# Will this change to a Trainium2 kernel pass its check?

The kernel runs 3 model parts in a row (lintf, moonenc, read2) on the 8 cores of one Trainium2 chip. It is written with Tile and Bass and kept as a source tree under src/, which a build step joins into one file. The check builds it, runs it in the instruction-level simulator with the race detector on, and compares the outputs with a reference. The source before the change passes.

## The change

~~~diff
--- a/src/moonenc/attend.py
+++ b/src/moonenc/attend.py
@@ -3,25 +3,24 @@
 from src.moonenc import config as C
 def heads(K, l):
     pe, act, dve, M, T = K.pe, K.act, K.dve, K.m, K.mm
-    x = M.qkvA
+    x, pe0 = M.qkvA, l * C.PE_B
     pe.wait_ge(T.land_qkv[l], 16)
-    k0, k1, q = (banks.half(K.pairs, n)[:52] for n in (4, 5, 6))
-    for n, out in enumerate((k0, k1)):
-        mm.turn(pe, K.c.ident, [(out[:, i * P : (i + 1) * P], x[:, 3 * n + i, 52:104]) for i in range(3)]).then_inc(T.peB, 1)
-    mm.turn(pe, K.c.ident, [(q[:, i * P : (i + 1) * P], x[:, i, 0:52]) for i in range(6)]).then_inc(T.peB, 1)
-    dve.wait_ge(T.peB, l * C.PE_B + 1)
-    dve.tensor_copy(M.kT[:52, :384], k0[:, :384]).then_inc(T.dvB, 1)
-    act.wait_ge(T.peB, l * C.PE_B + 2)
+    k0, k1, q0, q1 = (banks.half(K.pairs, n)[:52] for n in (4, 5, 7, 6))
+    for out, tiles, cols in ((k0, range(3), slice(52, 104)), (k1, range(3, 6), slice(52, 104)), (q0, range(1), slice(0, 52)), (q1, range(1, 6), slice(0, 52))):
+        pairs = [(out[:, n * P : (n + 1) * P], x[:, i, cols]) for n, i in enumerate(tiles)]
+        mm.turn(pe, K.c.ident, pairs).then_inc(T.peB, 1)
+    act.wait_ge(T.peB, pe0 + 2)
     act.activation(M.kT[:52, 384:], k1[:, :384], AF.Copy).then_inc(T.acB, 1)
-    dve.wait_ge(T.peB, l * C.PE_B + 3)
-    dve.tensor_copy(M.qT[:52], q[:, :768]).then_inc(T.dvB, 1)
+    for n, (dst, src) in enumerate(((M.kT[:52, :384], k0[:, :384]), (M.qT[:52, :P], q0[:, :P]), (M.qT[:52, P:], q1[:, : 5 * P]))):
+        dve.wait_ge(T.peB, pe0 + (1, 3, 4)[n])
+        dve.tensor_copy(dst, src).then_inc(T.dvB, 1)
 def moved(l, i):
     on_act = sum(t <= i for t in C.ON_ACT)
     return l * len(C.ON_ACT) + on_act, l * (6 - len(C.ON_ACT)) + i + 1 - on_act
 def scores(K, l, i):
     pe, M, T = K.pe, K.m, K.mm
-    if i == 0:
-        pe.wait_ge(T.dvB, l * C.DV_B + 2)
+    if i < 2:
+        pe.wait_ge(T.dvB, l * C.DV_B + 2 + i)
         pe.wait_ge(T.acB, l * C.AC_B + 1)
     if i >= 2:
         pe.wait_ge(T.ex, 6 * l + i - 1)
@@ -71,10 +70,10 @@
     dve.wait_ge(T.ex, 6 * l + 6)
     dve.reciprocal(M.rs[:], M.rs[:]).then_inc(T.dvB, 1)
     dve.wait_ge(T.va, 6 * l + 6)
-    dve.wait_ge(T.dvB, l * C.DV_B + 3)
+    dve.wait_ge(T.dvB, l * C.DV_B + 4)
     out = banks.bank(K.pairs, 6)[:, :312].rearrange("p (i e) -> p i e", e=52)
     dve.tensor_tensor(M.mix[:], out, M.rs[:].unsqueeze(2).to_broadcast([P, 6, 52]), OP.mult).then_inc(T.dvB, 1)
-    pool.wait_ge(T.dvB, l * C.DV_B + 4)
+    pool.wait_ge(T.dvB, l * C.DV_B + 5)
     exchange.scatter(pool, M.mixA[:], M.mix[:], T.land_mix[l], getattr(T, f"out_mix{l}"), "R (S r) i e -> S (i r) R e", r=16)
 def run(K, l):
     def spin(count):
--- a/src/moonenc/config.py
+++ b/src/moonenc/config.py
@@ -7,6 +7,6 @@
 GAIN, VEC = 32, 32
 ROW = 64
 PE_A, AC_A, DV_A, PO_A = 5, 5, 12, 1
-PE_B, AC_B, DV_B = 3, 1, 4
+PE_B, AC_B, DV_B = 4, 1, 5
 PE_C, AC_C, DV_C, PO_C = 8, 5, 9, 1
 
--- a/src/moonenc/program.py
+++ b/src/moonenc/program.py
@@ -34,21 +34,23 @@
         project.turn_by_position(K, l)
         if l == 0:
             late.window(K, LC.LATE_WINDOWS[1])
+            spin(4, 5)
             late.send(K, 0)
             late.wait_all(K, K.pe, LC.LATE_WINDOWS[1].stop)
         else:
             fill.window(K, WINDOWS[2])
+            spin(4, 2)
             fill.wait_all(K, K.pe, WINDOWS[2].stop)
         attend.run(K, l)
         if l == 0:
             late.window(K, LC.LATE_WINDOWS[2])
-            mlp.merge(K, l, lambda: late.window(K, LC.LATE_WINDOWS[3]))
+            mlp.merge(K, l, lambda: (late.window(K, LC.LATE_WINDOWS[3]), spin(5, 3)))
             late.send(K, 1)
             late.wait_all(K, K.pe, 12)
         else:
             fill.window(K, WINDOWS[3])
             late.total(K, 1)
-            mlp.merge(K, l, lambda: (fill.window(K, WINDOWS[4]), K.pe.wait_ge(K.lm.y, 3)))
+            mlp.merge(K, l, lambda: (fill.window(K, WINDOWS[4]), spin(4, 2), K.pe.wait_ge(K.lm.y, 3)))
             fill.wait_all(K, K.pe, WINDOWS[4].stop)
         mlp.hidden(K, l)
         mlp.second(K, l)
--- a/src/read2/program.py
+++ b/src/read2/program.py
@@ -1,9 +1,11 @@
+from src.common import banks, warm
 from src.read2 import combine, fill, mlp, readout
 from src.read2.config import WINDOWS
 def enter(K):
     K.dve.wait_ge(K.mm.dvC, 18)
     mlp.enter(K)
     fill.window(K, WINDOWS[5])
+    warm.spin(K.pe, K.c.ident, banks.bank(K.pairs, 4), 5)
     mlp.hidden(K)
     mlp.partial(K)
     fill.window(K, WINDOWS[6])
~~~

## Review

The diff splits the query transposes in heads into banks 7 and 6, raises PE_B and DV_B, and adds spin calls. This look asks what the rest of src/moonenc/attend.py does with T.dvB, T.peB, the halves and banks of K.pairs, and what spin is there.

~~~text
$ cat -n src/moonenc/attend.py | sed -n '1,80p'
1	from src.common import banks, exchange, mm, softmax, warm
2	from src.common.names import AF, OP, P
3	from src.moonenc import config as C
4	def heads(K, l):
5	    pe, act, dve, M, T = K.pe, K.act, K.dve, K.m, K.mm
6	    x = M.qkvA
7	    pe.wait_ge(T.land_qkv[l], 16)
8	    k0, k1, q = (banks.half(K.pairs, n)[:52] for n in (4, 5, 6))
9	    for n, out in enumerate((k0, k1)):
10	        mm.turn(pe, K.c.ident, [(out[:, i * P : (i + 1) * P], x[:, 3 * n + i, 52:104]) for i in range(3)]).then_inc(T.peB, 1)
11	    mm.turn(pe, K.c.ident, [(q[:, i * P : (i + 1) * P], x[:, i, 0:52]) for i in range(6)]).then_inc(T.peB, 1)
12	    dve.wait_ge(T.peB, l * C.PE_B + 1)
13	    dve.tensor_copy(M.kT[:52, :384], k0[:, :384]).then_inc(T.dvB, 1)
14	    act.wait_ge(T.peB, l * C.PE_B + 2)
15	    act.activation(M.kT[:52, 384:], k1[:, :384], AF.Copy).then_inc(T.acB, 1)
16	    dve.wait_ge(T.peB, l * C.PE_B + 3)
17	    dve.tensor_copy(M.qT[:52], q[:, :768]).then_inc(T.dvB, 1)
18	def moved(l, i):
19	    on_act = sum(t <= i for t in C.ON_ACT)
20	    return l * len(C.ON_ACT) + on_act, l * (6 - len(C.ON_ACT)) + i + 1 - on_act
21	def scores(K, l, i):
22	    pe, M, T = K.pe, K.m, K.mm
23	    if i == 0:
24	        pe.wait_ge(T.dvB, l * C.DV_B + 2)
25	        pe.wait_ge(T.acB, l * C.AC_B + 1)
26	    if i >= 2:
27	        pe.wait_ge(T.ex, 6 * l + i - 1)
28	    for n in range(2):
29	        out = K.pairs[i % 2][:, n, :384]
30	        last = pe.matmul(out, M.qT[:, i * P : (i + 1) * P], M.kT[:, n * 384 : (n + 1) * 384], start=True, stop=True)
31	    last.then_inc(T.sc, 1)
32	def row_max(K, l, i):
33	    K.dve.wait_ge(K.mm.sc, 6 * l + i + 1)
34	    softmax.minus_max(K.dve, K.m.nm[:, i : i + 1], K.pairs[i % 2][:, :, :384]).then_inc(K.mm.mx, 1)
35	def weights(K, l, i):
36	    act, M, T = K.act, K.m, K.mm
37	    act.wait_ge(T.mx, 6 * l + i + 1)
38	    if i >= 2:
39	        act.wait_ge(T.tn, 6 * l + i - 1)
40	    pr = M.pr[:, i % 2, :].rearrange("p (n k) -> p n k", n=2)
41	    softmax.exps(act, pr, K.pairs[i % 2][:, :, :384], M.nm[:, i : i + 1], M.rs[:, i : i + 1]).then_inc(T.ex, 1)
42	def turned(K, l, i):
43	    pe, T = K.pe, K.mm
44	    pe.wait_ge(T.ex, 6 * l + i + 1)
45	    if i >= 2:
46	        a, d = moved(l, i - 2)
47	        pe.wait_ge(T.eva, a)
48	        pe.wait_ge(T.evd, d)
49	    out = banks.half(K.pairs, 4 + i % 2)
50	    pr = K.m.pr[:, i % 2, :]
51	    mm.turn(pe, K.c.ident, [(out[:, t * P : (t + 1) * P], pr[:, t * P : (t + 1) * P]) for t in range(6)]).then_inc(T.tn, 1)
52	def out_of_psum(K, l, i):
53	    T, src, dst = K.mm, banks.half(K.pairs, 4 + i % 2)[:, :768], K.m.pT[:, i % 2].rearrange("p t q -> p (t q)")
54	    engine = K.act if i in C.ON_ACT else K.dve
55	    engine.wait_ge(T.tn, 6 * l + i + 1)
56	    if i >= 2:
57	        engine.wait_ge(T.va, 6 * l + i - 1)
58	    if i in C.ON_ACT:
59	        K.act.activation(dst, src, AF.Copy).then_inc(T.eva, 1)
60	    else:
61	        K.dve.tensor_copy(dst, src).then_inc(T.evd, 1)
62	def values(K, l, i):
63	    pe, M, T = K.pe, K.m, K.mm
64	    a, d = moved(l, i)
65	    pe.wait_ge(T.eva, a)
66	    pe.wait_ge(T.evd, d)
67	    out = banks.bank(K.pairs, 6)[:, i * 52 : (i + 1) * 52]
68	    mm.chain(pe, out, [(M.pT[:, i % 2, t, :], M.qkvA[:, t, 104:156]) for t in range(6)]).then_inc(T.va, 1)
69	def divided(K, l):
70	    dve, pool, M, T = K.dve, K.pool, K.m, K.mm
71	    dve.wait_ge(T.ex, 6 * l + 6)
72	    dve.reciprocal(M.rs[:], M.rs[:]).then_inc(T.dvB, 1)
73	    dve.wait_ge(T.va, 6 * l + 6)
74	    dve.wait_ge(T.dvB, l * C.DV_B + 3)
75	    out = banks.bank(K.pairs, 6)[:, :312].rearrange("p (i e) -> p i e", e=52)
76	    dve.tensor_tensor(M.mix[:], out, M.rs[:].unsqueeze(2).to_broadcast([P, 6, 52]), OP.mult).then_inc(T.dvB, 1)
77	    pool.wait_ge(T.dvB, l * C.DV_B + 4)
78	    exchange.scatter(pool, M.mixA[:], M.mix[:], T.land_mix[l], getattr(T, f"out_mix{l}"), "R (S r) i e -> S (i r) R e", r=16)
79	def run(K, l):
80	    def spin(count):
~~~

The lines show heads writes halves 4 to 6, scores waits on T.dvB only at i equal to 0, and run at line 79 starts with a nested spin. This look asks in which order run issues scores, turned, values and spin, and which bank its spin writes.

~~~text
$ cat -n src/moonenc/attend.py | sed -n '79,120p'
79	def run(K, l):
80	    def spin(count):
81	        warm.spin(K.pe, K.c.ident, banks.bank(K.pairs, 7), count)
82	    heads(K, l)
83	    spin(1)
84	    for i in range(2):
85	        scores(K, l, i)
86	        row_max(K, l, i)
87	    spin(3)
88	    for i in range(C.TILES):
89	        weights(K, l, i)
90	        if i and i - 1 in C.ON_ACT:
91	            out_of_psum(K, l, i - 1)
92	        if i + 2 < C.TILES:
93	            scores(K, l, i + 2)
94	            row_max(K, l, i + 2)
95	        turned(K, l, i)
96	        if i not in C.ON_ACT:
97	            out_of_psum(K, l, i)
98	        if i:
99	            values(K, l, i - 1)
100	    values(K, l, C.TILES - 1)
101	    divided(K, l)
102	    K.act.preload_act_table(AF.Gelu_apprx_tanh)
~~~

The diff calls warm.spin, banks.bank and banks.half, all imported from src/common. This look asks where src/common defines spin, bank and half, and where spin is used across src.

~~~text
$ grep -rnE 'def (spin|bank|half|turn|chain)\b|spin\(|psum|pairs *=' src
src/common/mm.py:1:def chain(pe, out, pairs, start=True, stop=True):
src/common/mm.py:2:    pairs = list(pairs)
src/common/mm.py:6:def turn(pe, ident, pairs):
src/common/warm.py:2:def spin(pe, ident, bank, count):
src/common/banks.py:3:    return [nc.alloc_psum_tensor(f"pair{k}", [P, 2, 512], F32) for k in range(4)]
src/common/banks.py:4:def bank(pairs, k):
src/common/banks.py:6:def half(pairs, k):
src/common/vectors.py:2:def turn(pe, c, psum, at, n, width, blocks):
src/common/vectors.py:6:        out = psum[: width // blocks, j * step : j * step + n]
src/common/vectors.py:9:def out(act, cols, psum, n, blocks):
src/common/vectors.py:11:    src = psum[:, : blocks * step].rearrange("p (j v) -> p j v", v=step)[:, :, :n]
src/moonenc/mlp.py:20:    warm.spin(pe, K.c.ident, banks.bank(K.pairs, 6), 1)
src/moonenc/mlp.py:34:    warm.spin(pe, K.c.ident, banks.bank(K.pairs, 6), 1)
src/moonenc/mlp.py:41:            pairs = []
src/moonenc/normed.py:23:        pairs = [(bank[: C.KP, b * C.OWN : (b + 1) * C.OWN], x[:, 2 * n + b, :]) for b in range(2)]
src/moonenc/attend.py:52:def out_of_psum(K, l, i):
src/moonenc/attend.py:80:    def spin(count):
src/moonenc/attend.py:81:        warm.spin(K.pe, K.c.ident, banks.bank(K.pairs, 7), count)
src/moonenc/attend.py:83:    spin(1)
src/moonenc/attend.py:87:    spin(3)
src/moonenc/attend.py:91:            out_of_psum(K, l, i - 1)
src/moonenc/attend.py:97:            out_of_psum(K, l, i)
src/moonenc/program.py:15:    def spin(bank, count):
src/moonenc/program.py:16:        warm.spin(K.pe, K.c.ident, banks.bank(K.pairs, bank), count)
src/moonenc/program.py:30:            spin(4, 3)
src/moonenc/program.py:32:        spin(4, 2)
src/read2/fill.py:17:            pairs = [(out[:, t * P : (t + 1) * P], R.tab[:, g * C.TILES + t, b * P : (b + 1) * P]) for t in range(C.TILES)]
src/read2/fill.py:19:            pairs = [(out[64 * (t // 4) : 64 * (t // 4) + 64, (t % 4) * P : (t % 4 + 1) * P], R.tab[:, g * C.TILES + t, 512:]) for t in range(C.TILES)]
src/lintf/norm1.py:10:    psum = banks.half(K.pairs, 3)
src/lintf/norm1.py:11:    vectors.turn(pe, c, psum, C.VEC, 4, C.D, 8).then_inc(K.vec, 1)
src/lintf/norm1.py:13:    vectors.out(act, c.cols[:, :32], psum, 4, 8).then_inc(K.vec, 1)
src/lintf/mix.py:19:    spin(3)
src/lintf/mix.py:58:    spin(2)
src/lintf/mix.py:78:        spin(2)
src/lintf/mlp.py:65:    pairs = [(K.c.pick[:, 80 - 16 * i : 176 - 16 * i], L.got[:, i, : C.NEXT]) for i in range(i0, i0 + n)]
src/lintf/merge.py:14:        pairs = [(c.ident[:96, :96], L.xo[:, at]), (c.ones[0:1, :96], c.rows[C.ROW_O : C.ROW_O + 1, at])]
src/lintf/late.py:33:        pairs = [(c.ones[row, :96], c.rows[row, at])] + [(c.pick[:, 80 - 16 * i : 176 - 16 * i], L.got[:, i, at]) for i in range(6)]
src/lintf/program.py:16:    def spin(bank, count):
src/lintf/program.py:17:        warm.spin(K.pe, K.c.ident, banks.bank(K.pairs, bank), count)
src/lintf/program.py:19:    spin(4, 8)
(48 lines in all)
~~~

Run calls heads, then spin at line 83 on bank 7 with no wait printed between, and the changed heads puts q0 in half 7. The grep points to banks.py lines 4 to 6 and warm.py line 2. This look asks which bytes bank and half cover.

~~~text
$ cat -n src/common/banks.py | sed -n '1,12p'
1	from src.common.names import BF, F32, P
2	def place(nc):
3	    return [nc.alloc_psum_tensor(f"pair{k}", [P, 2, 512], F32) for k in range(4)]
4	def bank(pairs, k):
5	    return pairs[k // 2][:, k % 2, :]
6	def half(pairs, k):
7	    return pairs[k // 2][:, k % 2, :].bitcast(BF)
~~~

The earlier grep put spin at line 2 of src/common/warm.py, and heads at line 82 of attend.py is followed by spin at line 83 on bank 7. This look asks which columns and partitions of its bank spin writes, and whether it waits.

~~~text
$ cat -n src/common/warm.py | sed -n '1,12p'
1	from src.common.names import P
2	def spin(pe, ident, bank, count):
3	    out = bank.rearrange("p (n c) -> p n c", c=P)
4	    rhs = ident[:].unsqueeze(1).to_broadcast([P, 4, P])
5	    for _ in range(count):
6	        pe.matmul(out, ident[:], rhs, start=True, stop=True)
~~~

The grep put a spin helper at lines 15 and 16 of src/moonenc/program.py and calls of it on bank 4 at lines 30 and 32. The diff adds more on banks 4 and 5. This look asks what precedes and follows each added spin.

~~~text
$ cat -n src/moonenc/program.py | sed -n '1,65p'
1	from src.common import banks, warm
2	from src.lintf import config as LC
3	from src.lintf import late
4	from src.moonenc import attend, mlp, normed, project
5	from src.moonenc import config as C
6	from src.read2 import fill
7	from src.read2.config import WINDOWS
8	def prepare(K):
9	    K.pool.memset(K.m.hM[96:, 3, :], 1.0).then_inc(K.mm.vec, 1)
10	    for n, t in enumerate((K.m.qT, K.m.kT)):
11	        K.pool.wait_ge(K.mm.vec, 3 + n)
12	        K.pool.memset(t[:], 0.0).then_inc(K.mm.vec, 1)
13	def run(K):
14	    M, T = K.m, K.mm
15	    def spin(bank, count):
16	        warm.spin(K.pe, K.c.ident, banks.bank(K.pairs, bank), count)
17	    for n, sends in (("ready", 1), ("mix", 1), ("h", 4), ("p", 4)):
18	        K.pool.wait_ge(getattr(K.lm, "out_" + n), 16 * sends)
19	    K.pool.sem_inc(T.vec, 1)
20	    for e in (K.pe, K.act, K.dve):
21	        e.wait_ge(T.vec, 6)
22	    fill.wait_all(K, K.pe, WINDOWS[0].stop)
23	    for l in range(2):
24	        K.dve.wait_ge(K.lm.y if l == 0 else T.dvC, 1 if l == 0 else C.DV_C)
25	        normed.rows(K, M.x0 if l == 0 else M.x[:], T.dvA, T.poA, l * C.PO_A, l * C.DV_A)
26	        if l == 0:
27	            late.window(K, LC.LATE_WINDOWS[0])
28	        else:
29	            fill.window(K, WINDOWS[1])
30	            spin(4, 3)
31	        normed.turned(K, M.hT, C.GAIN + 2 * l, 0, T.peA, T.acA, T.dvA, l * C.PE_A, l * C.AC_A, l * C.DV_A)
32	        spin(4, 2)
33	        project.sums(K, l)
34	        project.turn_by_position(K, l)
35	        if l == 0:
36	            late.window(K, LC.LATE_WINDOWS[1])
37	            late.send(K, 0)
38	            late.wait_all(K, K.pe, LC.LATE_WINDOWS[1].stop)
39	        else:
40	            fill.window(K, WINDOWS[2])
41	            fill.wait_all(K, K.pe, WINDOWS[2].stop)
42	        attend.run(K, l)
43	        if l == 0:
44	            late.window(K, LC.LATE_WINDOWS[2])
45	            mlp.merge(K, l, lambda: late.window(K, LC.LATE_WINDOWS[3]))
46	            late.send(K, 1)
47	            late.wait_all(K, K.pe, 12)
48	        else:
49	            fill.window(K, WINDOWS[3])
50	            late.total(K, 1)
51	            mlp.merge(K, l, lambda: (fill.window(K, WINDOWS[4]), K.pe.wait_ge(K.lm.y, 3)))
52	            fill.wait_all(K, K.pe, WINDOWS[4].stop)
53	        mlp.hidden(K, l)
54	        mlp.second(K, l)
~~~

Lines 2 to 6 of warm.py show spin waits on nothing and writes all columns of its bank; banks.py lines 4 to 7 put half 7 on the same bytes as bank 7. Hazard one: spin at attend.py line 83 against the DVE read of q0. Hazard two: counts of T.dvB and T.peB. Hazard three: added spins on banks 4 and 5. Who else touches these counts?

~~~text
$ grep -rnE '\b(peB|dvB|acB|PE_B|DV_B|AC_B)\b' src
src/moonenc/config.py:10:PE_B, AC_B, DV_B = 3, 1, 4
src/moonenc/plan.py:35:NAMES = ("peA", "acA", "dvA", "poA", "peB", "acB", "dvB", "sc", "mx", "ex", "tn", "evd", "eva", "va", "peC", "acC", "dvC", "poC", "vec")
src/moonenc/attend.py:10:        mm.turn(pe, K.c.ident, [(out[:, i * P : (i + 1) * P], x[:, 3 * n + i, 52:104]) for i in range(3)]).then_inc(T.peB, 1)
src/moonenc/attend.py:11:    mm.turn(pe, K.c.ident, [(q[:, i * P : (i + 1) * P], x[:, i, 0:52]) for i in range(6)]).then_inc(T.peB, 1)
src/moonenc/attend.py:12:    dve.wait_ge(T.peB, l * C.PE_B + 1)
src/moonenc/attend.py:13:    dve.tensor_copy(M.kT[:52, :384], k0[:, :384]).then_inc(T.dvB, 1)
src/moonenc/attend.py:14:    act.wait_ge(T.peB, l * C.PE_B + 2)
src/moonenc/attend.py:15:    act.activation(M.kT[:52, 384:], k1[:, :384], AF.Copy).then_inc(T.acB, 1)
src/moonenc/attend.py:16:    dve.wait_ge(T.peB, l * C.PE_B + 3)
src/moonenc/attend.py:17:    dve.tensor_copy(M.qT[:52], q[:, :768]).then_inc(T.dvB, 1)
src/moonenc/attend.py:24:        pe.wait_ge(T.dvB, l * C.DV_B + 2)
src/moonenc/attend.py:25:        pe.wait_ge(T.acB, l * C.AC_B + 1)
src/moonenc/attend.py:72:    dve.reciprocal(M.rs[:], M.rs[:]).then_inc(T.dvB, 1)
src/moonenc/attend.py:74:    dve.wait_ge(T.dvB, l * C.DV_B + 3)
src/moonenc/attend.py:76:    dve.tensor_tensor(M.mix[:], out, M.rs[:].unsqueeze(2).to_broadcast([P, 6, 52]), OP.mult).then_inc(T.dvB, 1)
src/moonenc/attend.py:77:    pool.wait_ge(T.dvB, l * C.DV_B + 4)
~~~

The diff shows added spins on bank 4 after windows, before attend.run and inside merge, and on bank 5 inside the layer 0 merge. For hazard three, this look asks which code under src reaches a bank, a half or a pair of K.pairs, so that live readers of banks 4 and 5 can be found.

~~~text
$ grep -rnE 'banks\.(bank|half)\(|pairs\[|K\.pairs' src
src/schedule.py:23:    K.pairs, K.ring, K.c = banks.place(nc), stream.ring(tc), Consts(nc)
src/schedule.py:51:    both = [K.c.ident, K.r.h2A, K.r.tab, K.r.tabT, K.r.tab4, *K.pairs]
src/schedule.py:52:    return [t[:] for t in found + K.pairs], [t[:] for t in own + both if t is not K.r.finA]
src/common/banks.py:5:    return pairs[k // 2][:, k % 2, :]
src/common/banks.py:7:    return pairs[k // 2][:, k % 2, :].bitcast(BF)
src/moonenc/mlp.py:15:    out = banks.half(K.pairs, 0)
src/moonenc/mlp.py:20:    warm.spin(pe, K.c.ident, banks.bank(K.pairs, 6), 1)
src/moonenc/mlp.py:22:    acc = banks.bank(K.pairs, 1)[: C.OWN, : C.D]
src/moonenc/mlp.py:34:    warm.spin(pe, K.c.ident, banks.bank(K.pairs, 6), 1)
src/moonenc/mlp.py:39:        acc = banks.bank(K.pairs, 4 + g)
src/moonenc/mlp.py:54:    acc = banks.bank(K.pairs, 0)[: C.OWN, : C.D]
src/moonenc/project.py:19:        mm.chain(pe, banks.bank(K.pairs, 2 + n)[: C.OWN, : C.D], [(M.hT[:, b, :], M.w[name][:, b, :]) for b in range(C.KB)]).then_inc(T.peA, 1)
src/moonenc/project.py:23:    qk = K.pairs[1][: C.OWN, :, : C.D].rearrange("p t (h e) -> p t h e", e=C.E)
src/moonenc/project.py:27:    v = banks.bank(K.pairs, 4)[: C.OWN, : C.D].rearrange("p (h e) -> p h e", e=C.E)
src/moonenc/normed.py:22:        bank = banks.half(K.pairs, 2 * pair + n)
src/moonenc/normed.py:26:        bank = banks.half(K.pairs, 2 * pair + n)
src/moonenc/attend.py:8:    k0, k1, q = (banks.half(K.pairs, n)[:52] for n in (4, 5, 6))
src/moonenc/attend.py:29:        out = K.pairs[i % 2][:, n, :384]
src/moonenc/attend.py:34:    softmax.minus_max(K.dve, K.m.nm[:, i : i + 1], K.pairs[i % 2][:, :, :384]).then_inc(K.mm.mx, 1)
src/moonenc/attend.py:41:    softmax.exps(act, pr, K.pairs[i % 2][:, :, :384], M.nm[:, i : i + 1], M.rs[:, i : i + 1]).then_inc(T.ex, 1)
src/moonenc/attend.py:49:    out = banks.half(K.pairs, 4 + i % 2)
src/moonenc/attend.py:53:    T, src, dst = K.mm, banks.half(K.pairs, 4 + i % 2)[:, :768], K.m.pT[:, i % 2].rearrange("p t q -> p (t q)")
src/moonenc/attend.py:67:    out = banks.bank(K.pairs, 6)[:, i * 52 : (i + 1) * 52]
src/moonenc/attend.py:75:    out = banks.bank(K.pairs, 6)[:, :312].rearrange("p (i e) -> p i e", e=52)
src/moonenc/attend.py:81:        warm.spin(K.pe, K.c.ident, banks.bank(K.pairs, 7), count)
src/moonenc/program.py:16:        warm.spin(K.pe, K.c.ident, banks.bank(K.pairs, bank), count)
src/read2/readout.py:7:    a, b = (banks.half(K.pairs, n) for n in (2, 3))
src/read2/readout.py:23:    out = [K.pairs[g % 2][:, n, :] for n in range(2)]
src/read2/readout.py:34:    softmax.minus_max(dve, out[:, g : g + 1], K.pairs[g % 2][:]).then_inc(T.mx, 1)
src/read2/readout.py:44:    softmax.exps(act, pr, K.pairs[g % 2][:], R.nm[:, g : g + 1], R.gs[:, g : g + 1]).then_inc(T.ex, 1)
src/read2/readout.py:52:    out = banks.half(K.pairs, 4 + g % 2)
src/read2/readout.py:63:    out = K.pairs[3][:, :, : C.HALF]
src/read2/mlp.py:37:    turned = [banks.half(K.pairs, n)[: C.KP, :384] for n in range(2)]
src/read2/mlp.py:48:    acc = banks.bank(K.pairs, 2)
src/read2/mlp.py:58:    out = banks.half(K.pairs, 3)[: C.KP, :256]
src/read2/mlp.py:68:        acc = banks.bank(K.pairs, 4 + n)[:, : C.HALF]
src/read2/mlp.py:80:    R, z = K.r, K.pairs[0][: C.OWN, :, : C.HALF]
src/read2/mlp.py:87:    z = K.pairs[0][: C.OWN, :, : C.HALF]
src/read2/fill.py:15:        out = banks.half(K.pairs, C.FILL[u][0])
src/read2/fill.py:27:        src = banks.half(K.pairs, C.FILL[u][0])
(73 lines in all)
~~~

The K.pairs tensors come from nc.alloc_psum_tensor at banks.py line 3. For hazard one, whether anything but the printed semaphores orders two engines on such a tensor decides the outcome. This look asks what docs says of alloc_psum_tensor and of automatic ordering or races.

~~~text
$ grep -rnE 'alloc_psum_tensor|[Rr]ace|raw tensor|automatic(ally)? (order|sync|depend|wait)' docs
(library or docs, not printed)
~~~

Waits on and increments of T.peB and T.dvB occur in attend.py alone, answering hazard two. The pairs grep listed users of banks 4 and 5, also fill.py lines 15 and 27. The pairs grep also listed src/schedule.py lines 51 and 52 for K.pairs. Does schedule.py place this code where anything orders engines beyond the printed semaphores?

~~~text
$ cat -n src/schedule.py | sed -n '10,75p'
10	from src.moonenc import loads as moonenc_loads
11	from src.moonenc import program as moonenc
12	from src.moonenc.plan import Marks as MoonencMarks
13	from src.moonenc.plan import Plan as MoonencPlan
14	from src.read2 import fill
15	from src.read2 import loads as read2_loads
16	from src.read2 import program as read2
17	from src.read2.config import FILL
18	from src.read2.plan import Marks as Read2Marks
19	from src.read2.plan import Plan as Read2Plan
20	def setup(tc, ins):
21	    nc = tc.nc
22	    K = SimpleNamespace(tc=tc, nc=nc, pe=nc.tensor, act=nc.scalar, dve=nc.vector, pool=nc.gpsimd, sp=nc.sync)
23	    K.pairs, K.ring, K.c = banks.place(nc), stream.ring(tc), Consts(nc)
24	    K.made, K.vec, K.end, K.end2, K.gone, K.gone2 = (tc.alloc_semaphore(n) for n in ("made", "vec", "end", "end2", "gone", "gone2"))
25	    K.l, K.lm = LintfPlan(nc), LintfMarks(tc)
26	    K.m, K.mm = MoonencPlan(nc, K.l.y), MoonencMarks(tc)
27	    K.r, K.rm = Read2Plan(nc, K.m.y), Read2Marks(tc)
28	    K.ins = {n: {k[len(n) + 1 :]: v for k, v in ins.items() if k.startswith(n + "_")} for n in ("lintf", "moonenc", "read2")}
29	    return K
30	def weights(K):
31	    loads = lintf_loads.loads(K.l, K.c, K.ins["lintf"]) | moonenc_loads.loads(K.m, K.c, K.ins["moonenc"]) | read2_loads.loads(K.r, K.ins["read2"])
32	    stream.run(K.act, K, order.EARLY, order.N, loads)
33	    stream.run(K.sp, K, order.FIRST, order.N, loads)
34	    pid = K.sp.partition_id()
35	    loads |= lintf_loads.own(K.l, K.ins["lintf"], pid) | moonenc_loads.own(K.c, K.ins["moonenc"], pid)
36	    stream.run(K.sp, K, order.OWN + order.REST, order.N, loads)
37	def spread_results(K, y0, y1):
38	    K.pool.wait_ge(K.rm.land_h2, 16)
39	    exchange.gather(K.pool, y0[:, :, :], K.l.y[:], K.rm.land_y0, K.rm.sent, "R p f -> S R p f")
40	    exchange.gather(K.pool, y1[:, :, :], K.m.y[:], K.rm.land_y1, K.rm.sent, "R p f -> S R p f")
41	    K.sp.wait_ge(K.rm.land_y0, 16)
42	    K.sp.wait_ge(K.rm.land_y1, 16)
43	    K.sp.sem_inc(K.gone, 1)
44	def placed(K):
45	    own = [getattr(K.r, n) for n in K.r.READOUT]
46	    found = []
47	    for plan in (K.c, K.l, K.m, K.r):
48	        for v in vars(plan).values():
49	            found += v if isinstance(v, list) else list(v.values()) if isinstance(v, dict) else [v]
50	    found = [t for t in found if hasattr(t, "alloc_name") and all(t is not o for o in own)]
51	    both = [K.c.ident, K.r.h2A, K.r.tab, K.r.tabT, K.r.tab4, *K.pairs]
52	    return [t[:] for t in found + K.pairs], [t[:] for t in own + both if t is not K.r.finA]
53	def run(tc, ins, outs):
54	    K = setup(tc, ins)
55	    nc = tc.nc
56	    y = [nc.dram_tensor(f"y{n}_all", [8, 96, width], BF) for n, width in ((0, 1024), (1, 416))]
57	    layers, readout_only = placed(K)
58	    with tc.tile_critical(name="layers", done={(K.end, 1): layers, (K.gone, 1): [t[:, :, :] for t in y]}):
59	        K.act.preload_act_table(AF.Exp)
60	        weights(K)
61	        lintf.run(K)
62	        moonenc.run(K)
63	        read2.enter(K)
64	        spread_results(K, *y)
65	        fill.wait_all(K, K.pool, len(FILL))
66	        K.pool.sem_inc(K.end, 1)
67	    for n in range(2):
68	        nc.sync.dma_start(outs[n].rearrange("(i s r) c -> s i r c", s=8, r=16), y[n][:, :, :].rearrange("s (i r) c -> s i r c", r=16))
69	    tc.no_sync_barrier()
70	    with tc.tile_critical(name="readout", done={(K.end2, 1): readout_only, (K.gone2, 1): [K.r.finA[:]]}):
71	        read2.leave(K)
72	        K.sp.wait_ge(K.rm.land_fin, 16)
73	        K.sp.sem_inc(K.gone2, 1)
74	        for n in ("qkv0", "qkv1", "mix0", "mix1"):
75	            K.pool.wait_ge(getattr(K.mm, "out_" + n), 16)
~~~

Line 58 of schedule.py opens tc.tile_critical, and line 62 runs moonenc inside it, so the answer rests on whether such a section leaves ordering to the written waits. SKILL.md line 168 in docs pointed to the critical-sections part of 02-tile.md. For hazard one, what do docs say of waits inside tile_critical?

~~~text
$ grep -rnE 'tile_critical|[Cc]ritical section' docs/trainium-docs/programming-models/02-tile.md
(library or docs, not printed)
~~~

For hazard three, the pairs grep put project.py line 27 on bank 4, and program.py lines 34 to 37 run project.turn_by_position shortly before the added spin(4, 5). This look asks who reads that bank 4 tile and whether PE waits for the read.

~~~text
$ cat -n src/moonenc/project.py | sed -n '1,50p'
1	from src.common import banks, exchange, mm
2	from src.common.names import AF, OP
3	from src.common.stream import RING
4	from src.moonenc import config as C
5	from src.order import N
6	def tables(K):
7	    pool, c, M = K.pool, K.c, K.mm
8	    for n in ("cos", "sin"):
9	        pool.wait_ge(K.ring[N["m." + n] % RING], 16 * (N["m." + n] // RING + 1))
10	    pool.tensor_scalar(c.turn[:, 0], c.turn_raw[:], C.SCALE, None, OP.mult).then_inc(M.vec, 1)
11	    pool.tensor_copy(c.turn[:, 1], c.turn_raw[:]).then_inc(M.vec, 1)
12	def sums(K, l):
13	    pe, M, T = K.pe, K.m, K.mm
14	    pe.wait_ge(T.dvA, l * C.DV_A + 6)
15	    pe.wait_ge(T.acA, l * C.AC_A + 2)
16	    for n, name in enumerate("qkv"):
17	        load = N[f"m.w{name}{l}"]
18	        pe.wait_ge(K.ring[load % RING], 16 * (load // RING + 1))
19	        mm.chain(pe, banks.bank(K.pairs, 2 + n)[: C.OWN, : C.D], [(M.hT[:, b, :], M.w[name][:, b, :]) for b in range(C.KB)]).then_inc(T.peA, 1)
20	def turn_by_position(K, l):
21	    act, dve, pool, M, T = K.act, K.dve, K.pool, K.m, K.mm
22	    pe0, ac0, dv0 = l * C.PE_A, l * C.AC_A, l * C.DV_A
23	    qk = K.pairs[1][: C.OWN, :, : C.D].rearrange("p t (h e) -> p t h e", e=C.E)
24	    for n in range(2):
25	        act.wait_ge(T.peA, pe0 + 3 + n)
26	        act.activation(M.qkv[:, :, n, 32:], qk[:, n, :, 32:], AF.Copy, scale=C.SCALE if n == 0 else 1.0).then_inc(T.acA, 1)
27	    v = banks.bank(K.pairs, 4)[: C.OWN, : C.D].rearrange("p (h e) -> p h e", e=C.E)
28	    act.wait_ge(T.peA, pe0 + 5)
29	    act.activation(M.qkv[:, :, 2, :], v, AF.Copy).then_inc(T.acA, 1)
30	    src = qk[:, :, :, :32].rearrange("p t h (m two) -> p two t h m", two=2)
31	    dst = M.qkv[:, :, 0:2, :32].rearrange("p h t (m two) -> p two t h m", two=2)
32	    cos, sin = (K.c.turn[:, :, n, :].unsqueeze(2).to_broadcast([C.OWN, 2, 8, 16]) for n in range(2))
33	    dve.wait_ge(T.vec, 2)
34	    dve.wait_ge(T.acA, ac0 + 4)
35	    for n, (part, table) in enumerate(((0, cos), (1, sin), (1, cos), (0, sin))):
36	        dve.tensor_tensor(M.tmp[:, n], src[:, part], table, OP.mult).then_inc(T.dvA, 1)
37	    for n, op in enumerate((OP.subtract, OP.add)):
38	        dve.wait_ge(T.dvA, dv0 + 8 + 2 * n)
39	        dve.tensor_tensor(dst[:, n], M.tmp[:, 2 * n], M.tmp[:, 2 * n + 1], op).then_inc(T.dvA, 1)
40	    pool.wait_ge(T.dvA, dv0 + 12)
41	    pool.wait_ge(T.acA, ac0 + 5)
42	    src = M.qkv[:].rearrange("p h t e -> p h (t e)")
43	    exchange.scatter(pool, M.qkvA[:], src, T.land_qkv[l], getattr(T, f"out_qkv{l}"), "R (i r) S c -> S (R r) i c", r=16)
~~~

By line 118 of 02-tile.md, Tile itself does not order the instructions of a tile_critical body against each other, which closes hazard one as firing. In project.py, line 29 has ACT read bank 4, which line 19 fills; the printed lines show no PE wait on that read before the added spin(4, 5), so hazard three stays open. The check is to show whether the race on bank 7 is reported.

## Verdict

1. The change moves the first query transpose, q0, from half 6 to half 7, gives it its own T.peB increment and DVE copy, and adds spins on banks 4 and 5.
2. Before, attend.py line 8 used halves 4, 5 and 6. The spin at line 83 wrote bank 7, which heads did not use. banks.py lines 4 to 7 place half 7 on the same bytes as bank 7.
3. Now PE issues q0, q1 and then, right after heads in run, spin(1). warm.py lines 2 to 6 contain no wait and write all columns and partitions of bank 7. DVE waits for the third T.peB increment and then copies q0 into M.qT. The first PE wait on T.dvB comes later, in scores (line 85 onward). Nothing therefore orders the spin after the DVE read. schedule.py lines 58 and 62 run this code in a tile_critical body, whose instructions Tile does not order against each other. This hazard fires, and spin can replace q0.
4. Counts: T.peB and T.dvB occur in attend.py alone outside plan.py. Four turns match PE_B = 4; three copies, the reciprocal and the product match DV_B = 5. Waits 4 and 5 match, so this hazard is closed.
5. The added spins: project.py line 29 reads bank 4 on ACT. The wait before spin(4, 5), and the readers around the other added spins, were not read. This stays open, and likely adds a race at most.
6. The spin has no wait, so it adds no deadlock. The bank 7 race weighs most.

Forecast: data race.

## The check

~~~text
tile_stack_lintf_moonenc_read2.py: 41 modules, 1648 lines
E   concourse.bass_interp.WorkerRaceCondition: Worker process crashed during simulation: 1 (exit code 1), 2 (exit code 1), 3 (exit code 1), 4 (exit code 1), 5 (exit code 1), 6 (exit code 1), 7 (exit code 1), 8 (exit code 1)
E   Worker 1 raised bass_rust.PsumBankConflict: PSUM bank conflict (core 0): PE WRITE(pair3) and the earlier DVE READ(pair3) both use PSUM bank 7, partitions 0-31, and nothing orders them: the earlier instruction is DVE instruction #85 and engine PE is only synchronized with DVE instructions through #83. Two engines may not access one 2048-byte PSUM bank within the same 32-partition quadrant at the same time, reads included and whether or not their bytes overlap (here partitions 0-51 on DVE and 0-127 on PE): the bank is one single-ported RAM per partition and the hardware does not arbitrate. On trn2 the NEFF runs to completion and NRT reports TRAINIUM_NC_ERROR_TYPE_PSUM_COLLISION (NRT_EXEC_COMPLETED_WITH_ERR, code 1004), a colliding read can return corrupted data and a colliding Activation or DVE write is mostly dropped; measured for every pairing of a PE write, an Activation read or write and a DVE read or write in one block, clean across quadrants and across banks. Order the two with a semaphore wait, or put them on different banks. (neuron-cc's scheduler fences such pairs, in a pa
E   Prior Instruction I-1321 : DVE TensorCopy wait:S[m_peB]>=3 out=[dt.bfloat16@timed_kernel/m_qT_151_set:[[768, 52], [1, 128]]] in=[dt.bfloat16@pair3_set+1024:[[2048, 52], [1, 128]]]  update:S[m_dvB]++1 layer=timed_kernel
E   Current Instruction I-1324 :  PE Matmult out=[dt.float32@pair3_set+512:[[1024, 128], [1, 512]]] in=[dt.bfloat16@timed_kernel/c_ident_94_set:[[128, 128], [0, 4], [1, 128]], dt.bfloat16@timed_kernel/c_ident_94_set:[[128, 128], [1, 128]]] start_tensor_calc=True stop_tensor_calc=True tile_size=(128, 128) tile_position=(0, 0)  layer=timed_kernel
E   Prior READ AP: PhysicalAccessPattern(ap=[[2048, 52], [1, 128]], offset=1024, dtype=dt.bfloat16, dynamic_ap_info=None, memref='pair3', memsetref='pair3_set', shape_register=None, bass_ap=None)
E   Current WRITE AP: PhysicalAccessPattern(ap=[[1024, 128], [1, 512]], offset=512, dtype=dt.float32, dynamic_ap_info=None, memref='pair3', memsetref='pair3_set', shape_register=None, bass_ap=None)
E   Prior Instruction Traceback:
E     File "test_sim_stack_lintf_moonenc_read2.py", line 1161, in test_tile_stack_lintf_moonenc_read2
E       _rtest()
E     File "test_sim_stack_lintf_moonenc_read2.py", line 867, in test_tile_stack_lintf_moonenc_read2
E       _ret = tile_stack_lintf_moonenc_read2_kernel(tc, ins, outs)
E     File "src/main.py:12, in tile_stack_lintf_moonenc_read2_kernel
E       schedule__run(tc, ins, outs)
E     File "src/schedule.py:62, in schedule__run
E       moonenc_program__run(K)
E     File "src/moonenc/program.py:44, in moonenc_program__run
E       moonenc_attend__run(K, l)
E     File "src/moonenc/attend.py:81, in moonenc_attend__run
E       moonenc_attend__heads(K, l)
E     File "src/moonenc/attend.py:16, in moonenc_attend__heads
E       dve.tensor_copy(dst, src).then_inc(T.dvB, 1)
E   Current Instruction Traceback:
E     File "test_sim_stack_lintf_moonenc_read2.py", line 1161, in test_tile_stack_lintf_moonenc_read2
E       _rtest()
E     File "test_sim_stack_lintf_moonenc_read2.py", line 867, in test_tile_stack_lintf_moonenc_read2
E       _ret = tile_stack_lintf_moonenc_read2_kernel(tc, ins, outs)
E     File "src/main.py:12, in tile_stack_lintf_moonenc_read2_kernel
E       schedule__run(tc, ins, outs)
E     File "src/schedule.py:62, in schedule__run
E       moonenc_program__run(K)
E     File "src/moonenc/program.py:44, in moonenc_program__run
E       moonenc_attend__run(K, l)
E     File "src/moonenc/attend.py:82, in moonenc_attend__run
E       spin(1)
E     File "src/moonenc/attend.py:80, in spin
E       common_warm__spin(K.pe, K.c.ident, common_banks__bank(K.pairs, 7), count)
E     File "src/common/warm.py:6, in common_warm__spin
E       pe.matmul(out, ident[:], rhs, start=True, stop=True)
E   (The other workers' errors are in this exception's `raised`, and on stderr.)
1 failed
~~~

## Finding the cause

The check names a DVE read of q0 in bank 7 and the spin of attend.py line 82 as unordered. A cure could place q0 in a bank that scores(0) overwrites only after T.dvB reaches 2. The pairs grep put normed.py lines 22 and 26 on halves of a pair. This look asks which pair it uses and which counts cover its reads.

~~~text
$ cat -n src/moonenc/normed.py | sed -n '1,45p'
1	from src.common import banks, mm, norm
2	from src.common.names import AF, OP
3	from src.moonenc import config as C
4	def rows(K, x, dv, po, po0, dv0, meanwhile=None):
5	    dve, pool, M = K.dve, K.pool, K.m
6	    var = M.mv[:, 1:2]
7	    norm.moments(dve, M.st, x, C.D).then_inc(dv, 1)
8	    dve.wait_ge(dv, dv0 + 1)
9	    dve.bn_aggr(M.mv[:], M.st[:]).then_inc(dv, 1)
10	    dve.wait_ge(dv, dv0 + 2)
11	    dve.tensor_scalar(var, var, C.EPS, None, OP.add).then_inc(dv, 1)
12	    pool.wait_ge(dv, dv0 + 3)
13	    norm.inverse(pool, M.rstd[:], var, K.c.half[: C.OWN]).then_inc(po, 1)
14	    if meanwhile:
15	        meanwhile()
16	    dve.wait_ge(po, po0 + 1)
17	    norm.center(dve, M.xh[:], x, M.mv[:, 0:1], M.rstd[:]).then_inc(dv, 1)
18	def turned(K, out, gain, pair, pe, ac, dv, pe0, ac0, dv0):
19	    x = K.m.xh[:].rearrange("p (c b) -> p b c", b=4)
20	    K.pe.wait_ge(dv, dv0 + 4)
21	    for n in range(2):
22	        bank = banks.half(K.pairs, 2 * pair + n)
23	        pairs = [(bank[: C.KP, b * C.OWN : (b + 1) * C.OWN], x[:, 2 * n + b, :]) for b in range(2)]
24	        mm.turn(K.pe, K.c.ident, pairs).then_inc(pe, 1)
25	    for n, engine, mark in ((0, K.dve, dv), (1, K.act, ac)):
26	        bank = banks.half(K.pairs, 2 * pair + n)
27	        engine.wait_ge(pe, pe0 + n + 1)
28	        for b in range(2):
29	            src, dst = bank[: C.KP, b * C.OWN : (b + 1) * C.OWN], out[: C.KP, 2 * n + b, :]
30	            at = gain + 4 * (2 * n + b)
31	            g = K.c.cols[: C.KP, at : at + 1]
32	            if n == 0:
33	                K.dve.tensor_scalar(dst, src, g, None, OP.mult).then_inc(mark, 1)
34	            else:
35	                K.act.activation(dst, src, AF.Copy, scale=g).then_inc(mark, 1)
~~~

The diff runs late.window and late.wait_all around attend.run at layer 0, and src/lintf/late.py was named by the first grep. For a bank that q0 might use instead, this look asks which banks late.window takes and what PE waits for in wait_all.

~~~text
$ cat -n src/lintf/late.py | sed -n '1,75p'
1	from src.common import banks, exchange, gaps, mm
2	from src.common.names import AF, OP, P
3	from src.lintf import config as C
4	def columns(n):
5	    return slice(C.NEXT + C.LATE_N * n, C.NEXT + C.LATE_N * (n + 1))
6	def window(K, units):
7	    pe, act, dve, L, M = K.pe, K.act, K.dve, K.l, K.lm
8	    for u in units:
9	        i, at = u // 2, columns(u % 2)
10	        gaps.wait_bank(pe, M.bd, M.ba, C.LATE, u)
11	        acc = banks.bank(K.pairs, C.LATE[u][0])[:, : C.LATE_N]
12	        mm.chain(pe, acc, [(L.hid[:, m, i * P : (i + 1) * P], L.wd[:, m, at]) for m in range(4)]).then_inc(M.bp, 1)
13	        if C.LATE[u][1] == "dve":
14	            dve.wait_ge(M.bp, u + 1)
15	            dve.tensor_copy(L.part[:, i, at], acc).then_inc(M.bd, 1)
16	        else:
17	            act.wait_ge(M.bp, u + 1)
18	            act.activation(L.part[:, i, at], acc, AF.Copy).then_inc(M.ba, 1)
19	def send(K, half):
20	    pool, L, M = K.pool, K.l, K.lm
21	    pool.wait_ge(K.mm.land_qkv0, 16)
22	    gaps.wait_all(pool, M.bd, M.ba, C.LATE, 6 * half + 6)
23	    tiles, at = slice(3 * half, 3 * half + 3), slice(C.NEXT, C.D)
24	    mark = M.land_b1 if half else M.land_b0
25	    exchange.scatter(pool, L.got[:, tiles, at], L.part[:, tiles, at], mark, M.out_b, "R (S r) i c -> S (R r) i c", r=16)
26	def total(K, pair):
27	    pe, dve, L, M, c = K.pe, K.dve, K.l, K.lm, K.c
28	    pe.wait_ge(M.land_b0, 16)
29	    pe.wait_ge(M.land_b1, 16)
30	    row = slice(C.ROW_D, C.ROW_D + 1)
31	    for n in range(2):
32	        at = columns(n)
33	        pairs = [(c.ones[row, :96], c.rows[row, at])] + [(c.pick[:, 80 - 16 * i : 176 - 16 * i], L.got[:, i, at]) for i in range(6)]
34	        acc = banks.bank(K.pairs, 2 * pair + n)[:96, : C.LATE_N]
35	        mm.chain(pe, acc, pairs).then_inc(M.bs, 1)
36	        dve.wait_ge(M.bs, n + 1)
37	        dve.tensor_tensor(L.y[:, at], acc, L.x2[:, at], OP.add).then_inc(M.y, 1)
38	def wait_all(K, engine, units):
39	    gaps.wait_all(engine, K.lm.bd, K.lm.ba, C.LATE, units)
~~~

The diff runs fill.window and fill.wait_all before attend.run at layer 1, and the pairs grep showed fill.py lines 15 and 27 taking a half by C.FILL. This look asks which waits guard a fill unit's bank and what fill.wait_all has PE wait for.

~~~text
$ cat -n src/read2/fill.py | sed -n '1,60p'
1	from src.common import banks, gaps, mm
2	from src.common.names import AF, P
3	from src.common.stream import RING
4	from src.read2 import config as C
5	from src.order import N
6	def wait_all(K, engine, units):
7	    gaps.wait_all(engine, K.rm.fd, K.rm.fa, C.FILL, units)
8	def turns(K, units):
9	    pe, R = K.pe, K.r
10	    for u in units:
11	        g, b = (u // 4, u % 4) if u < 24 else (u - 24, 4)
12	        gaps.wait_bank(pe, K.rm.fd, K.rm.fa, C.FILL, u)
13	        load = N[f"r.tab{g}"]
14	        pe.wait_ge(K.ring[load % RING], 16 * (load // RING + 1))
15	        out = banks.half(K.pairs, C.FILL[u][0])
16	        if b < 4:
17	            pairs = [(out[:, t * P : (t + 1) * P], R.tab[:, g * C.TILES + t, b * P : (b + 1) * P]) for t in range(C.TILES)]
18	        else:
19	            pairs = [(out[64 * (t // 4) : 64 * (t // 4) + 64, (t % 4) * P : (t % 4 + 1) * P], R.tab[:, g * C.TILES + t, 512:]) for t in range(C.TILES)]
20	        mm.turn(pe, K.c.ident, pairs).then_inc(K.rm.fp, 1)
21	def out(K, units, engine):
22	    R = K.r
23	    for u in units:
24	        if C.FILL[u][1] != engine:
25	            continue
26	        g, b = (u // 4, u % 4) if u < 24 else (u - 24, 4)
27	        src = banks.half(K.pairs, C.FILL[u][0])
28	        dst, src = (R.tabT[:, C.SLOT[g], b, :], src) if b < 4 else (R.tab4[:, g, :], src[:, :512])
29	        if engine == "dve":
30	            K.dve.wait_ge(K.rm.fp, u + 1)
31	            K.dve.tensor_copy(dst, src).then_inc(K.rm.fd, 1)
32	        else:
33	            K.act.wait_ge(K.rm.fp, u + 1)
34	            K.act.activation(dst, src, AF.Copy).then_inc(K.rm.fa, 1)
35	def window(K, units):
36	    turns(K, units)
37	    out(K, units, "act")
38	    out(K, units, "dve")
~~~

The FILL and WINDOWS tables in src/read2/config.py and the LATE and LATE_WINDOWS tables in src/lintf/config.py fix which banks each window touches. This look asks for their values.

~~~text
$ grep -rnE 'FILL|WINDOWS|LATE' src
src/schedule.py:17:from src.read2.config import FILL
src/schedule.py:65:        fill.wait_all(K, K.pool, len(FILL))
src/moonenc/program.py:7:from src.read2.config import WINDOWS
src/moonenc/program.py:22:    fill.wait_all(K, K.pe, WINDOWS[0].stop)
src/moonenc/program.py:27:            late.window(K, LC.LATE_WINDOWS[0])
src/moonenc/program.py:29:            fill.window(K, WINDOWS[1])
src/moonenc/program.py:36:            late.window(K, LC.LATE_WINDOWS[1])
src/moonenc/program.py:39:            late.wait_all(K, K.pe, LC.LATE_WINDOWS[1].stop)
src/moonenc/program.py:41:            fill.window(K, WINDOWS[2])
src/moonenc/program.py:43:            fill.wait_all(K, K.pe, WINDOWS[2].stop)
src/moonenc/program.py:46:            late.window(K, LC.LATE_WINDOWS[2])
src/moonenc/program.py:47:            mlp.merge(K, l, lambda: (late.window(K, LC.LATE_WINDOWS[3]), spin(5, 3)))
src/moonenc/program.py:51:            fill.window(K, WINDOWS[3])
src/moonenc/program.py:53:            mlp.merge(K, l, lambda: (fill.window(K, WINDOWS[4]), spin(4, 2), K.pe.wait_ge(K.lm.y, 3)))
src/moonenc/program.py:54:            fill.wait_all(K, K.pe, WINDOWS[4].stop)
src/read2/config.py:6:_WINDOWS = (
src/read2/config.py:13:FILL = sum(_WINDOWS, ())
src/read2/config.py:14:_ENDS = [sum(map(len, _WINDOWS[: n + 1])) for n in range(len(_WINDOWS))]
src/read2/config.py:15:WINDOWS = [range(end - len(w), end) for w, end in zip(_WINDOWS, _ENDS)]
src/read2/fill.py:7:    gaps.wait_all(engine, K.rm.fd, K.rm.fa, C.FILL, units)
src/read2/fill.py:12:        gaps.wait_bank(pe, K.rm.fd, K.rm.fa, C.FILL, u)
src/read2/fill.py:15:        out = banks.half(K.pairs, C.FILL[u][0])
src/read2/fill.py:24:        if C.FILL[u][1] != engine:
src/read2/fill.py:27:        src = banks.half(K.pairs, C.FILL[u][0])
src/read2/program.py:3:from src.read2.config import WINDOWS
src/read2/program.py:7:    fill.window(K, WINDOWS[5])
src/read2/program.py:11:    fill.window(K, WINDOWS[6])
src/read2/program.py:14:    fill.window(K, WINDOWS[7])
src/lintf/config.py:6:NEXT, LATE_N = 416, 304
src/lintf/config.py:7:LATE = ((5, "act"), (7, "act"), (6, "act"), (5, "act"), (7, "dve"), (6, "act"), (5, "dve"), (7, "dve"), (4, "act"), (5, "dve"), (7, "act"), (6, "act"))
src/lintf/config.py:8:LATE_WINDOWS = (range(0, 3), range(3, 7), range(7, 10), range(10, 12))
src/lintf/late.py:5:    return slice(C.NEXT + C.LATE_N * n, C.NEXT + C.LATE_N * (n + 1))
src/lintf/late.py:10:        gaps.wait_bank(pe, M.bd, M.ba, C.LATE, u)
src/lintf/late.py:11:        acc = banks.bank(K.pairs, C.LATE[u][0])[:, : C.LATE_N]
src/lintf/late.py:13:        if C.LATE[u][1] == "dve":
src/lintf/late.py:22:    gaps.wait_all(pool, M.bd, M.ba, C.LATE, 6 * half + 6)
src/lintf/late.py:34:        acc = banks.bank(K.pairs, 2 * pair + n)[:96, : C.LATE_N]
src/lintf/late.py:39:    gaps.wait_all(engine, K.lm.bd, K.lm.ba, C.LATE, units)
src/lintf/program.py:7:from src.read2.config import WINDOWS
src/lintf/program.py:70:    fill.window(K, WINDOWS[0])
~~~

The diff hands mlp.merge a callback that now holds spin(5, 3) or spin(4, 2), and mlp.py is a printed user of banks 4 and 5. This look asks where merge runs that callback and which reads of banks 4 and 5 may still be live then.

~~~text
$ cat -n src/moonenc/mlp.py | sed -n '1,62p'
1	from src.common import banks, mm, warm
2	from src.common.names import AF, OP, P
3	from src.common.stream import RING
4	from src.moonenc import config as C
5	from src.moonenc import normed
6	from src.order import N
7	def wait_load(K, name):
8	    n = N["m." + name]
9	    K.pe.wait_ge(K.ring[n % RING], 16 * (n // RING + 1))
10	def merge(K, l, meanwhile):
11	    pe, dve, M, T = K.pe, K.dve, K.m, K.mm
12	    pe0, dv0 = l * C.PE_C, l * C.DV_C
13	    pe.wait_ge(T.land_mix[l], 16)
14	    x = M.mixA[:].rearrange("p s e -> p (s e)").rearrange("p (c b) -> p b c", b=4)
15	    out = banks.half(K.pairs, 0)
16	    mm.turn(pe, K.c.ident, [(out[: C.KP, b * C.OWN : (b + 1) * C.OWN], x[:, b, :]) for b in range(4)]).then_inc(T.peC, 1)
17	    dve.wait_ge(T.peC, pe0 + 1)
18	    dve.tensor_copy(M.mT[:].rearrange("p b t -> p (b t)"), out[: C.KP, : 4 * C.OWN]).then_inc(T.dvC, 1)
19	    wait_load(K, f"wo{l}")
20	    warm.spin(pe, K.c.ident, banks.bank(K.pairs, 6), 1)
21	    pe.wait_ge(T.dvC, dv0 + 1)
22	    acc = banks.bank(K.pairs, 1)[: C.OWN, : C.D]
23	    mm.chain(pe, acc, [(M.mT[:, b, :], M.w["o"][:, b, :]) for b in range(C.KB)]).then_inc(T.peC, 1)
24	    dve.wait_ge(T.peC, pe0 + 2)
25	    dve.tensor_tensor(M.x[:], acc, M.x0 if l == 0 else M.x[:], OP.add).then_inc(T.dvC, 1)
26	    dve.wait_ge(T.dvC, dv0 + 2)
27	    meanwhile()
28	    normed.rows(K, M.x[:], T.dvC, T.poC, l * C.PO_C, dv0 + 2)
29	    normed.turned(K, M.hM, C.GAIN + 2 * l + 1, 1, T.peC, T.acC, T.dvC, pe0 + 2, l * C.AC_C, dv0 + 2)
30	def hidden(K, l):
31	    pe, act, M, T = K.pe, K.act, K.m, K.mm
32	    wait_load(K, f"up{l}")
33	    wait_load(K, f"b_up{l}")
34	    warm.spin(pe, K.c.ident, banks.bank(K.pairs, 6), 1)
35	    pe.wait_ge(T.dvC, l * C.DV_C + 8)
36	    pe.wait_ge(T.acC, l * C.AC_C + 2)
37	    m = 0
38	    for g, count in enumerate(C.UP):
39	        acc = banks.bank(K.pairs, 4 + g)
40	        for n in range(count):
41	            pairs = []
42	            for b in range(C.KB):
43	                k = C.KP + (b == C.KB - 1)
44	                pairs.append((M.up[:k, b, :].rearrange("p (c m) -> p m c", m=C.HB)[:, m + n, :], M.hM[:k, b, :]))
45	            last = mm.chain(pe, acc[:, n * C.OWN : (n + 1) * C.OWN], pairs)
46	        last.then_inc(T.peC, 1)
47	        act.wait_ge(T.peC, l * C.PE_C + 5 + g)
48	        dst = M.hid[:, m : m + count, :].rearrange("p m t -> p (m t)")
49	        act.activation(dst, acc[:, : count * C.OWN], AF.Gelu_apprx_tanh).then_inc(T.acC, 1)
50	        m += count
51	    act.preload_act_table(AF.Exp)
52	def second(K, l):
53	    pe, dve, M, T = K.pe, K.dve, K.m, K.mm
54	    acc = banks.bank(K.pairs, 0)[: C.OWN, : C.D]
55	    row = slice(C.ROW, C.ROW + 1)
56	    wait_load(K, "b_dn")
57	    mm.chain(pe, acc, [(K.c.ones[row, : C.OWN], K.c.rows[row, l * C.D : (l + 1) * C.D])], stop=False)
58	    wait_load(K, f"dn{l}")
59	    m = 0
60	    for g, count in enumerate(C.UP):
61	        pe.wait_ge(T.acC, l * C.AC_C + 3 + g)
62	        last = mm.chain(pe, acc, [(M.hid[:, m + n, :], M.dn[:, m + n, :]) for n in range(count)], start=False, stop=g == 2)
~~~

Line 31 of program.py gives normed.turned pair 0; project.py lines 14 and 15 make PE wait for both engines' reads. Layer 0 late units use banks 4 to 7, so bank 0 looks free for q0. mlp.py line 21 orders unit 9's DVE read before spin(5, 3). Which banks and engines do the FILL windows take before the layer 1 spins on bank 4?

~~~text
$ cat -n src/read2/config.py | sed -n '1,25p'
1	D, WIDE, EXTRA, HID, OWN, EPS = 576, 416, 160, 192, 16, 1e-6
2	KB, KP = 6, 96
3	GROUPS, TILES = 6, 8
4	HALF = 288
5	SLOT = (1, 2, 3, 0, 4, 5)
6	_WINDOWS = (
7	    ((5, "act"), (6, "dve"), (5, "act")),
8	    ((5, "act"), (7, "act")), ((5, "act"), (7, "dve"), (6, "dve"), (5, "act"), (7, "dve"), (6, "act")), ((4, "act"),),
9	    ((5, "act"), (7, "act"), (6, "act")),
10	    ((5, "act"), (7, "act"), (6, "act"), (5, "dve"), (7, "dve"), (6, "dve")), ((6, "act"), (7, "dve"), (6, "act"), (7, "dve")),
11	    ((6, "act"), (7, "dve"), (6, "act"), (7, "dve"), (6, "act")),
12	)
13	FILL = sum(_WINDOWS, ())
14	_ENDS = [sum(map(len, _WINDOWS[: n + 1])) for n in range(len(_WINDOWS))]
15	WINDOWS = [range(end - len(w), end) for w, end in zip(_WINDOWS, _ENDS)]
~~~

The files late.py and fill.py lean on gaps.wait_bank and gaps.wait_all, imported from src/common in both. The order of the added spins on bank 4 behind the reads of the window units depends on them. This look asks what each of the two functions waits for.

~~~text
$ cat -n src/common/gaps.py | sed -n '1,30p'
1	def moved(table, u):
2	    engine = table[u][1]
3	    return engine, sum(e == engine for _, e in table[: u + 1])
4	def wait_out(engine, dve_mark, act_mark, table, u):
5	    by, count = moved(table, u)
6	    engine.wait_ge(dve_mark if by == "dve" else act_mark, count)
7	def wait_all(engine, dve_mark, act_mark, table, units):
8	    for by, mark in (("dve", dve_mark), ("act", act_mark)):
9	        engine.wait_ge(mark, sum(e == by for _, e in table[:units]))
10	def wait_bank(engine, dve_mark, act_mark, table, u):
11	    before = [w for w in range(u) if table[w][0] == table[u][0]]
12	    if before:
13	        wait_out(engine, dve_mark, act_mark, table, before[-1])
~~~

gaps.wait_bank waits for the last unit on the same bank. In FILL, unit 11 has ACT read bank 4; units 12 to 14 wait for units 8 to 10, so spin(4, 2) in the layer 1 merge may follow unit 11 unordered. PE also waits there for wo1 through the ring. Does the stream behind those loads wait for any fill mark?

~~~text
$ grep -rnE 'rm\.f[adp]\b|wait_bank|wait_out|def (run|loads|own)|wait_ge' src/common
src/common/stream.py:4:def run(queue, K, names, numbers, loads):
src/common/stream.py:8:            queue.wait_ge(getattr(getattr(K, marks), semaphore), count)
src/common/stream.py:12:            queue.wait_ge(K.ring[n % RING], 16 * (n // RING))
src/common/consts.py:22:        pool.wait_ge(made, 2)
src/common/consts.py:25:        pool.wait_ge(made, 4)
src/common/consts.py:29:        nc.vector.wait_ge(made, 6)
src/common/gaps.py:4:def wait_out(engine, dve_mark, act_mark, table, u):
src/common/gaps.py:6:    engine.wait_ge(dve_mark if by == "dve" else act_mark, count)
src/common/gaps.py:9:        engine.wait_ge(mark, sum(e == by for _, e in table[:units]))
src/common/gaps.py:10:def wait_bank(engine, dve_mark, act_mark, table, u):
src/common/gaps.py:13:        wait_out(engine, dve_mark, act_mark, table, before[-1])
~~~

Whether spin(4, 2) may follow unit 11 unordered also turns on which code outside src/common waits on the fill marks. This look asks where fa, fd and fp of the read2 marks, or gaps functions, are used across src/read2, src/moonenc and src/lintf.

~~~text
$ grep -rnE '\.(fa|fd|fp)\b|gaps\.|fill\.wait' src
src/schedule.py:65:        fill.wait_all(K, K.pool, len(FILL))
src/moonenc/program.py:22:    fill.wait_all(K, K.pe, WINDOWS[0].stop)
src/moonenc/program.py:43:            fill.wait_all(K, K.pe, WINDOWS[2].stop)
src/moonenc/program.py:54:            fill.wait_all(K, K.pe, WINDOWS[4].stop)
src/read2/fill.py:7:    gaps.wait_all(engine, K.rm.fd, K.rm.fa, C.FILL, units)
src/read2/fill.py:12:        gaps.wait_bank(pe, K.rm.fd, K.rm.fa, C.FILL, u)
src/read2/fill.py:20:        mm.turn(pe, K.c.ident, pairs).then_inc(K.rm.fp, 1)
src/read2/fill.py:30:            K.dve.wait_ge(K.rm.fp, u + 1)
src/read2/fill.py:31:            K.dve.tensor_copy(dst, src).then_inc(K.rm.fd, 1)
src/read2/fill.py:33:            K.act.wait_ge(K.rm.fp, u + 1)
src/read2/fill.py:34:            K.act.activation(dst, src, AF.Copy).then_inc(K.rm.fa, 1)
src/lintf/late.py:10:        gaps.wait_bank(pe, M.bd, M.ba, C.LATE, u)
src/lintf/late.py:22:    gaps.wait_all(pool, M.bd, M.ba, C.LATE, 6 * half + 6)
src/lintf/late.py:39:    gaps.wait_all(engine, K.lm.bd, K.lm.ba, C.LATE, units)
~~~

The complete list in src shows fa and fd reached by attribute only in fill.py. stream.py line 8, which the earlier grep printed, reads a load's semaphore by string name, so a load could still wait for a fill mark. This look asks whether any string in src names fa, fd, fp or the rm marks.

~~~text
$ grep -rnE '["'"'"'](fa|fd|fp|rm)["'"'"']' src
src/read2/plan.py:51:NAMES = ("pe", "ac", "dv", "po", "fp", "fd", "fa", "sc", "mx", "ex", "tn", "ev", "va", "acc", "peC", "acC", "dvC", "sent")
~~~

That grep found these names as strings in read2/plan.py line 51 alone, so no load's wait names a fill mark by such a string. PE therefore has no printed wait on unit 11's ACT read of bank 4 before spin(4, 2). The run is to show whether bank 0, whose readers are waited for in both places, cures both conflicts.

The message names DVE's copy of q0 into M.qT and the PE matmul of spin(1), both in PSUM bank 7. The change put q0 in half 7 at attend.py line 8. PE issues its transposes, then the spin of line 82, before any wait on T.dvB; DVE may still be reading. Bank 0 suits q0: project.py lines 14 and 15 wait for the earlier reads, and scores(0) overwrites it after T.dvB counts the q0 copy. A second added spin(4, 2), in the layer 1 merge at program.py line 53, likely has the same fault: ACT reads bank 4 for fill unit 11, while units 12 to 14 wait for units 8 to 10. Bank 0 is free there, since mlp.py line 21 waits for the M.mT copy.

~~~diff
--- a/src/moonenc/attend.py
+++ b/src/moonenc/attend.py
@@ -5,7 +5,7 @@
     pe, act, dve, M, T = K.pe, K.act, K.dve, K.m, K.mm
     x, pe0 = M.qkvA, l * C.PE_B
     pe.wait_ge(T.land_qkv[l], 16)
-    k0, k1, q0, q1 = (banks.half(K.pairs, n)[:52] for n in (4, 5, 7, 6))
+    k0, k1, q0, q1 = (banks.half(K.pairs, n)[:52] for n in (4, 5, 0, 6))
     for out, tiles, cols in ((k0, range(3), slice(52, 104)), (k1, range(3, 6), slice(52, 104)), (q0, range(1), slice(0, 52)), (q1, range(1, 6), slice(0, 52))):
         pairs = [(out[:, n * P : (n + 1) * P], x[:, i, cols]) for n, i in enumerate(tiles)]
         mm.turn(pe, K.c.ident, pairs).then_inc(T.peB, 1)
--- a/src/moonenc/program.py
+++ b/src/moonenc/program.py
@@ -50,7 +50,7 @@
         else:
             fill.window(K, WINDOWS[3])
             late.total(K, 1)
-            mlp.merge(K, l, lambda: (fill.window(K, WINDOWS[4]), spin(4, 2), K.pe.wait_ge(K.lm.y, 3)))
+            mlp.merge(K, l, lambda: (fill.window(K, WINDOWS[4]), spin(0, 2), K.pe.wait_ge(K.lm.y, 3)))
             fill.wait_all(K, K.pe, WINDOWS[4].stop)
         mlp.hidden(K, l)
         mlp.second(K, l)
~~~

The check likely passes. The copy of q0 from bank 0 is complete before scores(0) writes there, the spin on bank 7 has no reader beside it, and the layer 1 merge spin writes bank 0 after the M.mT copy. Query values and semaphore counts stay as the change meant them.

~~~text
tile_stack_lintf_moonenc_read2.py: 41 modules, 1648 lines
Relative error of output 0 in the simulator: 3.094e-03
Relative error of output 1 in the simulator: 3.559e-03
Relative error of output 2 in the simulator: 8.994e-03
1 passed
~~~

The fix was run again with one part left out at a time (lines of the changed kernel):
- src/moonenc/attend.py:8: needed; without it: E   concourse.bass_interp.WorkerRaceCondition: Worker process crashed during simulation: 2 (exit code 1), 3 (exit code 1), 4 (exit code 1), 5 (exit code 1), 6 (exit code 1), 7 (exit code 1), 8 (exit c
- src/moonenc/program.py:53: needed; without it: E   concourse.bass_interp.WorkerRaceCondition: Worker process crashed during simulation: 1 (exit code 1), 2 (exit code 1), 3 (exit code 1), 4 (exit code 1), 5 (exit code 1), 6 (exit code 1), 7 (exit c

## Why

In src/moonenc/attend.py the change put q0 in half 7, the bank of the spin that run issues right after heads. DVE copies q0 into M.qT, and PE has no wait on T.dvB between q0's transpose and that spin; the check named this pair in bank 7 of pair3. In the layer 1 merge of src/moonenc/program.py an added spin wrote bank 4, which ACT reads for fill unit 11; no PE wait on that read is printed before it. Moving q0 and this spin to bank 0 passed. Leaving out either part gave WorkerRaceCondition, but the cut texts name no bank, so the second pair rests on the source. In these runs the spin after heads failed in the bank of a DVE read that PE had not waited for, and held where no copy in heads read its bank.

Read before the verdict: src/moonenc/attend.py:1-80, src/moonenc/attend.py:79-120, src/common/banks.py:1-12, src/common/warm.py:1-12, src/moonenc/program.py:1-65, src/schedule.py:10-75, src/moonenc/project.py:1-50.
